# Will this change to a Trainium2 kernel pass its check?

The kernel runs 3 model parts in a row (retnet, hunyuan, clip) on the 8 cores of one Trainium2 chip. It is written with Tile and Bass and kept as a source tree under src/, which a build step joins into one file. The check builds it, runs it in the instruction-level simulator with the race detector on, and compares the outputs with a reference. The source before the change passes.

## The change

~~~diff
--- a/src/clip/attn.py
+++ b/src/clip/attn.py
@@ -24,7 +24,7 @@
     yield Cost(
         ("pe", mm(width, len(pair))), ("dve", len(groups) * dve(width, 0.1 * per_group)),
         ("act", len(groups) * act(width, 0.28)), bank="s", banks=len(groups) * per_group, hold=1,
-        needs=arrivals, rank=2, sets=("exp", l, ch.name, pair),
+        needs=arrivals, takes=("probs", len(groups), (l, ch.name, pair)), rank=2, sets=("exp", l, ch.name, pair),
     )
     banks = []
     for heads in groups:
@@ -91,7 +91,8 @@
     yield Cost(
         ("pe", mm(cols, tiles) * 1.15), *([("act", act(cut * cols, 0.1))] if cut else []),
         ("dve", 0.1 + (tiles - cut) * cols * 0.0006), bank="t",
-        needs=[("probs", l, ch.name, pair)], rank=2, sets=("pt", l, ch.name, pair),
+        needs=[("probs", l, ch.name, pair)], takes=("pt", 1, (l, ch.name, pair)), frees=("probs", (l, ch.name, pair)),
+        rank=2, sets=("pt", l, ch.name, pair),
     )
     ps = k.bank("t", [P, tiles, cols], BF)
     pt = k.scratch("pt", [P, tiles, cols], BF)
@@ -104,7 +105,8 @@
     nc.vector.tensor_copy(pt[:, cut:], ps[:, cut:])
     yield Cost(
         ("pe", mm(cols, tiles) * 1.15), ("act", act(s.n, 0.15)), ("dve", dve(s.n)), bank="mm",
-        needs=[("pt", l, ch.name, pair)] + [("v", l, c.name) for c in CHUNKS[: ch.index + 1]], rank=2,
+        needs=[("pt", l, ch.name, pair)] + [("v", l, c.name) for c in CHUNKS[: ch.index + 1]],
+        frees=("pt", (l, ch.name, pair)), rank=2,
         sets=("attended", l, ch.name) if pair == PAIRS[-1] else None,
     )
     rows = HD * len(pair)
--- a/src/clip/config.py
+++ b/src/clip/config.py
@@ -79,7 +79,7 @@
         self.ranks = {}
         self.events = {}
         self.marks = [(0.0, None)]
-        self.norms = set()
+        self.ring_sizes = {"probs": ROTATING["probs"][1], "pt": ROTATING["pt"][1], "ln": 2}
         self.mark = None
         self.now = 0.0
     def rank(self, engine):
--- a/src/clip/layer.py
+++ b/src/clip/layer.py
@@ -7,8 +7,12 @@
 from src.clip.norm import add_bias, layer_norm, reduce_partials
 from src.clip.output import finish
 from src.clip.plan import BLOCK, PRIORITY
-from src.clip.project import line_up, make_attention_tiles, project_k, project_out, project_q, project_v
-from src.clip.sends import RINGS, RINGS_KV, all_gather, open_exchanges, scatter_partials, send_cost, swap
+from src.clip.project import (
+    line_up, make_attention_tiles, make_kv_tiles, project_k, project_out, project_q, project_v,
+)
+from src.clip.sends import (
+    RINGS, RINGS_KV, all_gather, kv_exchanges, open_exchanges, scatter_partials, send_cost, swap,
+)
 from src.clip.start import first_norm, first_residual, make_picks
 from src.clip.vectors import spread_first_gains, spread_rest
 def make_stream_tiles(k):
@@ -25,10 +29,10 @@
     for l in range(LAYERS):
         yield from line_up(k, ch, l)
         yield from project_k(k, ch, l)
-        yield send_cost(("k", l, name), ch, RINGS_KV)
+        yield send_cost(("k", l, name), ch, RINGS_KV, needs=())
         swap(k, ch, l, 0)
         yield from project_v(k, ch, l)
-        yield send_cost(("v", l, name), ch, RINGS_KV)
+        yield send_cost(("v", l, name), ch, RINGS_KV, needs=())
         swap(k, ch, l, 1)
         yield from project_q(k, ch, l)
         yield from attend(k, ch, l)
@@ -63,16 +67,19 @@
             for i in range(2 * s.n // P):
                 places[s.row0 // P + i] = k.tokens[ch.name], i * P // DIES
     return places
+def early_exchanges(k):
+    make_kv_tiles(k)
+    return kv_exchanges(k, 0)
 def prepare(k):
     k.rank(k.nc.tensor)
     make_picks(k)
     spread_first_gains(k)
 def before(k, steps, left):
     yield from steps
-    yield Cost(("pool", 0.5), sets=("open",), rank=0)
-    open_exchanges(k, left)
-    yield Cost(("pool", 0.5), sets=("left",), lag=12.0, rank=0)
-    left.send(k.block)
+    yield Cost(("pool", 1.2), sets=("open",), rank=0)
+    open_exchanges(k)
+    yield Cost(("pool", 0.5), needs=[("v", 0, "b")], sets=("left",), lag=12.0, rank=0)
+    left.send(k.first_block)
     yield Cost(("dma", 0.5), needs=[("left",)], rank=0)
     left.store()
 def both_layers(k, arrivals, steps, left):
--- a/src/clip/norm.py
+++ b/src/clip/norm.py
@@ -3,7 +3,7 @@
 from src.common.names import ACT, ALU, BF, P, each, spread
 from src.common.norm import RSQRT_SCALE, centred, feature_sum, mean_square, rsqrt_bits
 from src.common.planner import Cost, act, dve, mm
-from src.clip.config import CHUNKS, DIM, EPS, GROUP, MT, VECTORS
+from src.clip.config import DIM, EPS, GROUP, MT, VECTORS
 from src.clip.sends import slot
 def rsqrt(k, v, name):
     rows, n = v.shape
@@ -18,10 +18,8 @@
     cols = MT * no
     x, h = k.t[f"x_{ch.name}"], k.t[f"h{'am'[which]}_{ch.name}"]
     gain, bias = k.col(("g_a", "g_m")[which], l), k.col(("b_a", "b_m")[which], l)
-    turn = (2 * l + which) * len(CHUNKS) + ch.index
-    before = [("normed", turn - 2)] if turn - 2 in k.norms else []
-    k.norms.add(turn)
-    yield Cost(("act", act(cols)), ("pe", 0.35), join=True, bank="t", keep=True, needs=before, rank=1)
+    key = l, which, ch.name
+    yield Cost(("act", act(cols)), ("pe", 0.35), join=True, bank="t", keep=True, takes=("ln", 1, key), rank=1)
     xb = k.scratch("ln_x", [P, MT, no], BF)
     nc.scalar.copy(xb[:], x[:])
     ps = sum_bank(k, xb, no)
@@ -38,7 +36,7 @@
     yield Cost(("pool", 0.1 + cols / 500), rank=1)
     cg = k.scratch("ln_cg", [P, MT, no])
     nc.gpsimd.tensor_tensor(cg[:], c[:], each(gain, no), op=ALU.mult)
-    yield Cost(("dve", 2 * dve(cols * 1.1)), join=True, rank=1, sets=("normed", turn))
+    yield Cost(("dve", 2 * dve(cols * 1.1)), join=True, frees=("ln", key), rank=1)
     nc.vector.scalar_tensor_tensor(cg[:], spread(rstd, 1, MT), RSQRT_SCALE, cg[:], op0=ALU.mult, op1=ALU.mult)
     k.block.release(slot("h", ch))
     own = h[:, bass.ds(k.rank(nc.vector), 1), :, :].rearrange("p o m t -> p (o m) t")
--- a/src/clip/project.py
+++ b/src/clip/project.py
@@ -4,8 +4,22 @@
 from src.common.planner import Cost, act, mm
 from src.clip.config import CHUNKS, GROUP, HD, LAYERS, MT, QKV, tile_groups
 from src.clip.loads import K4_COPY, Q4
-from src.clip.sends import slot
+from src.clip.sends import kv_block, slot
 QUADRANTS = "other quadrants of the PSUM bank"
+def make_kv_tiles(k):
+    for l in range(LAYERS):
+        for ch in CHUNKS:
+            k.tile(f"koth{l}_{ch.name}", [P, 3, ch.n], BF)
+            for i, s in enumerate(ch.subs):
+                if s.n == P:
+                    k.tile(f"voth{l}_{ch.name}{i}", [P, QKV], BF)
+        k.tile(f"v_tail{l}", [P, QKV], BF)
+    k.v_tiles = lambda ch, s, l: v_tiles(k, ch, s, l)
+def v_tiles(k, ch, s, l):
+    i = ch.subs.index(s)
+    if s.n == P:
+        return k.t[f"vown_{ch.name}{i}"][:], k.t[f"voth{l}_{ch.name}{i}"][:], False
+    return k.t[f"v_tail{l}"][0:HD, :], k.t[f"v_tail{l}"][HD:P, :], True
 def make_attention_tiles(k):
     nc = k.nc
     for ch in CHUNKS:
@@ -13,24 +27,11 @@
         k.tile(f"q_{ch.name}", [P, 3, n], BF)
         k.tile(f"kown_{ch.name}", [P, 3, n], BF)
         k.tile(f"mix_{ch.name}", [P, 3, n], BF)
-        nc.gpsimd.memset(k.t[f"kown_{ch.name}"][HD:P, 2, :], 0.0)
-        nc.gpsimd.memset(k.t[f"mix_{ch.name}"][HD:P, 2, :], 0.0)
         for i, s in enumerate(ch.subs):
             if s.n == P:
                 k.tile(f"vown_{ch.name}{i}", [P, QKV], BF)
-        for l in range(LAYERS):
-            k.tile(f"koth{l}_{ch.name}", [P, 3, n], BF)
-            for i, s in enumerate(ch.subs):
-                if s.n == P:
-                    k.tile(f"voth{l}_{ch.name}{i}", [P, QKV], BF)
-    for l in range(LAYERS):
-        k.tile(f"v_tail{l}", [P, QKV], BF)
-    def v_tiles(ch, s, l):
-        i = ch.subs.index(s)
-        if s.n == P:
-            return k.t[f"vown_{ch.name}{i}"][:], k.t[f"voth{l}_{ch.name}{i}"][:], False
-        return k.t[f"v_tail{l}"][0:HD, :], k.t[f"v_tail{l}"][HD:P, :], True
-    k.v_tiles = v_tiles
+        nc.gpsimd.memset(k.t[f"kown_{ch.name}"][HD:P, 2, :], 0.0)
+        nc.gpsimd.memset(k.t[f"mix_{ch.name}"][HD:P, 2, :], 0.0)
 def slots(ap, s):
     return ap.rearrange("p (r t) -> p r t", r=GROUP)[:, :, s.at : s.at + s.own]
 def attention_input(k, ch, l):
@@ -58,7 +59,8 @@
     q, kown = k.t[f"q_{ch.name}"], k.t[f"kown_{ch.name}"]
     for i in range(2):
         yield from project(k, ch, l, "w_k", i * P, needs=[("cols", 1)])
-        k.block.release(slot("k", ch, l - 1))
+        if l:
+            kv_block(k, l - 1).release(slot("k", ch, l - 1))
         k.mark = nc.scalar.activation(kown[:, i, :], k.ps[:], ACT.Identity, bias=k.col("b_k01", l)[:, i : i + 1])
     bias = k.col("b_qk4", l)
     if l:
@@ -79,7 +81,8 @@
         needs = [("w_v", l), *read_by_all(l - 1)]
         yield Cost(("pe", mm(QKV, MT)), ("act", act(QKV, 0.1)), bank="mm", needs=needs, rank=3)
         w = k.w["w_v", l]
-        k.block.release(slot("v", ch, l - 1))
+        if l:
+            kv_block(k, l - 1).release(slot("v", ch, l - 1))
         own, _, _ = k.v_tiles(ch, s, l)
         ps = k.bank("mm", [s.n, QKV])
         hv = k.t[f"hv_{ch.name}"]
--- a/src/clip/sends.py
+++ b/src/clip/sends.py
@@ -2,18 +2,20 @@
 from src.common.exchange import numbered
 from src.common.handover import rows_to_rank0
 from src.common.planner import Cost
-from src.clip.config import CHUNKS, LAYERS, P, run_index
-def open_exchanges(k, left):
-    landing = [k.t["yall"], left.rows]
-    for ch in CHUNKS:
-        landing += [k.t[f"{n}{w}_{ch.name}"] for n in ("h", "recv") for w in ("a", "m")]
-        for l in range(LAYERS):
-            landing += sum(kv_landing(k, ch, l), [])
+from src.clip.config import CHUNKS, P, run_index
+def kv_exchanges(k, l):
+    landing = sum((part for ch in CHUNKS for part in kv_landing(k, ch, l)), [])
+    return landing, [slot(kind, ch, l) for kind in "kv" for ch in CHUNKS]
+def open_exchanges(k):
     n = len(CHUNKS)
-    kinds = numbered(h=n, part=n, out=n, k=LAYERS * n, v=LAYERS * n)
-    k.block = k.exchange.open(landing, kinds + [left.slot], reads=3, alternate_barrier_sems=True)
-def send_cost(event, ch, rings):
-    return Cost(("pool", 0.25), ("ring", rings * ch.n / P), join=True, needs=[("open",)], sets=event, lag=LATENCY, rank=0)
+    landing, slots = kv_exchanges(k, 1)
+    landing += [k.t["yall"]] + [k.t[f"{n}{w}_{ch.name}"] for ch in CHUNKS for n in ("h", "recv") for w in ("a", "m")]
+    slots = numbered(h=n, part=n, out=n) + slots
+    k.block = k.exchange.open(landing, slots, reads=3, settle=False, alternate_barrier_sems=True)
+def kv_block(k, l):
+    return k.block if l else k.first_block
+def send_cost(event, ch, rings, needs=(("open",),)):
+    return Cost(("pool", 0.25), ("ring", rings * ch.n / P), join=True, needs=needs, sets=event, lag=LATENCY, rank=0)
 LATENCY = 3.0
 RINGS, RINGS_KV = 1.3, 1.6
 def slot(kind, ch, l=0):
@@ -26,11 +28,10 @@
     keys = [(k.t[f"kown_{ch.name}"][:], k.t[f"koth{l}_{ch.name}"][:])]
     return keys, [k.v_tiles(ch, s, l)[:2] for s in ch.subs]
 def kv_landing(k, ch, l):
-    keys, values = kv_moves(k, ch, l)
-    whole = [k.t[f"v_tail{l}"][:] if k.v_tiles(ch, s, l)[2] else v for s, (_, v) in zip(ch.subs, values)]
-    return [b for _, b in keys], whole
+    values = [k.t[f"voth{l}_{ch.name}{i}" if s.n == P else f"v_tail{l}"] for i, s in enumerate(ch.subs)]
+    return [k.t[f"koth{l}_{ch.name}"][:]], [v[:] for v in values]
 def swap(k, ch, l, which):
-    swap_dies(k.block, slot("kv"[which], ch, l), kv_moves(k, ch, l)[which], kv_landing(k, ch, l)[which])
+    swap_dies(kv_block(k, l), slot("kv"[which], ch, l), kv_moves(k, ch, l)[which], kv_landing(k, ch, l)[which])
 def collect_output(k, ch):
     yall, src = k.t["yall"], k.t[f"y_{ch.name}"]
     def places(me):
--- a/src/common/exchange.py
+++ b/src/common/exchange.py
@@ -4,24 +4,30 @@
 def numbered(**counts):
     return [f"{name}{i}" for name, n in counts.items() for i in range(n)]
 class Exchange:
-    RING = 25
+    RING = 36
     def __init__(self, tc):
-        self.tc, self.block = tc, None
+        self.tc, self.block, self.unsettled = tc, None, []
     def open_first(self, landing, slot):
         return self.open(landing, numbered(unused=self.RING - 1) + [slot])
-    def open(self, landing, slots, reads=0, **how):
-        self.close()
+    def open(self, landing, slots, reads=0, settle=True, **how):
+        self.close(settle)
         stack = ExitStack()
         assert len(slots) + reads <= self.RING, "the ring is too small"
         landing = [t[:] for t in landing]
         cc = stack.enter_context(self.tc.collective(replica_groups=CHIP, shared_outs=landing, sems=len(slots) + reads, **how))
         self.block = Block(self.tc, cc, stack, slots)
         return self.block
-    def close(self):
+    def close(self, settle=True):
         if self.block is not None:
-            self.block.settle(0)
+            self.unsettled.append(self.block)
+            if settle:
+                self.settle()
             self.block.stack.close()
             self.block = None
+    def settle(self):
+        for block in self.unsettled:
+            block.settle(0)
+        self.unsettled = []
 class Block:
     def __init__(self, tc, cc, stack, slots):
         self.tc, self.cc, self.stack = tc, cc, stack
--- a/src/common/memory.py
+++ b/src/common/memory.py
@@ -16,7 +16,7 @@
 place("retnet", "retnet.sends", y=3072)
 place("hunyuan", "retnet.keep", w_o_a=16896, own=4096)
 place("hunyuan", "retnet.w_o", heads=11264, memx=4096, gap=512, hT=16896)
-place("hunyuan", "retnet.w_o", gathered=16896, part=8448)
+place("hunyuan", "retnet.w_o", gathered=16896, part=14080)
 place("hunyuan", "hunyuan.part", w_o_b=14080, spare=1792)
 place("hunyuan", "hunyuan.w_mod01", xn=11264)
 place("hunyuan", "retnet.rows", x=24576)
@@ -33,14 +33,14 @@
 place("hunyuan", "hunyuan.w_o_a", w_up=16896)
 place("hunyuan", "hunyuan.w_cq", w_mod345=16896)
 place("hunyuan", "hunyuan.w_cq", w_down=16896, gate=5632, hid=9216, recv=16896)
+place("hunyuan", "hunyuan.gate", part_b=2816)
 place("clip", "hunyuan.own", tokens_a=2816, **{"hunyuan.o_a": 1280})
 place("clip", "hunyuan.w_up", xn=7680)
 place("clip", "hunyuan.w_up", late=15744, **{"hunyuan.o_b": 1152})
 place("clip", "hunyuan.gathered", h0=6400, hid=6400, x=3200)
 place("clip", "hunyuan.part", hm=6400, mix=2048, own=5120)
 place("clip", "hunyuan.spare", cols=1792)
-place("clip", "hunyuan.w_down", w_up=25600, w_down=25600, other=7680, smask=10240, pt=4096)
-place("clip", "hunyuan.middle", probs=8960, y=7680)
+place("clip", "hunyuan.w_down", w_up=25600, w_down=25600, smask=10240, pt=4096, y=7680, other=7680, probs=8960)
 place("clip", "hunyuan.text", recv=9600, temp=4224)
 place("clip", "hunyuan.kept_a", w_qkv=20480, masks=2560, rows=960, tokens_bc=7680, yall=15360, ha=6400)
 place("clip", "clip.tokens_bc", w_o=7680)
@@ -61,10 +61,10 @@
     "hunyuan cross": "fixed h.w_o_a h.w_o_b h.w_cq h.w_co_a h.w_co_b h.cross h.second h.kept_a h.kept_b h.gathered",
     "hunyuan up": """
         fixed h.w_up h.gathered h.part h.w_down h.gate h.hid h.recv h.t4 h.xb h.u3 h.second h.kept_b
-        c.tokens_a c.w_qkv c.masks c.rows c.tokens_bc c.cols""",
+        c.tokens_a c.w_qkv c.masks c.rows c.tokens_bc c.cols c.other""",
     "hunyuan down": """
-        fixed h.o_a h.o_b h.part h.w_down h.hid h.recv h.t4 h.second h.kept_b
-        c.tokens_a c.w_qkv c.masks c.rows c.tokens_bc c.cols""",
+        fixed h.o_a h.o_b h.part h.w_down h.part_b h.hid h.recv h.t4 h.second h.kept_b
+        c.tokens_a c.w_qkv c.masks c.rows c.tokens_bc c.cols c.other""",
     "clip start": """
         fixed h.o_a h.o_b c.xn c.tokens_a c.h0 c.hid c.x c.hm c.mix c.own c.cols c.other c.w_qkv c.masks c.rows
         c.tokens_bc c.yall c.ha""",
--- a/src/common/planner.py
+++ b/src/common/planner.py
@@ -2,11 +2,12 @@
 class Cost:
     def __init__(
         self, *ops, join=False, side=False, bank=None, banks=1, hold=None, keep=False, free=False,
-        needs=(), sets=None, lag=0.0, rank=5,
+        needs=(), sets=None, lag=0.0, takes=None, frees=None, rank=5,
     ):
         self.ops, self.join, self.side, self.hold = ops, join, side, hold
         self.bank, self.banks, self.keep, self.free = bank, banks, keep, free
         self.needs, self.sets, self.lag, self.rank = needs, sets, lag, rank
+        self.takes, self.frees = takes, frees
 def mm(n, count=1):
     return count * (n / 2000 + 0.0025)
 def act(n, fixed=0.17):
@@ -26,6 +27,21 @@
         self.warm = self.warm or self.busy > self.HIGH
         self.end = start + took
         return took
+class TileRings:
+    def __init__(self, sizes):
+        self.sizes, self.made, self.live = sizes, {}, set()
+    def has_room(self, takes):
+        ring, n, _ = takes
+        made = self.made.get(ring, [])
+        first = len(made) - self.sizes[ring]
+        return not any((ring, key) in self.live for key in made[max(first, 0):max(first + n, 0)])
+    def step(self, cost):
+        if cost.takes:
+            ring, n, key = cost.takes
+            self.made.setdefault(ring, []).extend([key] * n)
+            self.live.add((ring, key))
+        if cost.frees:
+            self.live.discard(cost.frees)
 class Stream:
     def __init__(self, name, gen, priority):
         self.name, self.gen, self.priority = name, gen, priority
@@ -39,13 +55,13 @@
 def run(k, gens, priority, block):
     clock = dict.fromkeys(("pe", "act", "dve", "pool", "dma", "ring"), 0.0)
     banks = {tag: [[0.0, int(n)] for n in numbers] for tag, numbers in k.bank.plan.items()}
-    events, array = k.events, ArrayClock()
+    events, array, rings = k.events, ArrayClock(), TileRings(k.ring_sizes)
     streams = [Stream(n, g, i) for i, (n, g) in enumerate(gens)]
     while True:
         options = []
         for s in streams:
             c = s.cost
-            if c is None or any(e not in events for e in c.needs):
+            if c is None or any(e not in events for e in c.needs) or c.takes and not rings.has_room(c.takes):
                 continue
             at = max([s.done + HOP if c.join or c.side else s.ready, *(events[e] for e in c.needs)])
             if not c.side:
@@ -86,6 +102,7 @@
         if c.sets:
             events[c.sets] = t + c.lag
         k.marks.append((t, None))
+        rings.step(c)
         s.cost = next(s.gen, None)
         s.index += 1
         k.marks[-1] = (t, k.mark)
--- a/src/hunyuan/config.py
+++ b/src/hunyuan/config.py
@@ -29,11 +29,12 @@
     "x1b": "kept_a", "mixT": "kept_a", "qT": "heads", "kT": "heads", "V": "heads", "hT": "hT",
     "qc": "second", "cT": "second", "x2rows": "second", "rall": "second", "x2tok": "second", "cAll": "gathered",
     "mix2": "cross", "x2b": "cross", "csq": "cross", "gate": "gate", "hid": "hid", "xb": "xb", "recv": "recv",
+    "part_a": "part", "part_b": "part_b",
     "": "kept_b",
 }
 ROTATING = {
     "xh": ("xn", 4), "pt": ("pt", 3), "mix": ("mix", 2), "u": ("kept_a", 2), "p": ("cross", 2), "cpt": ("cross", 2),
-    "q2": ("cross", 2), "part": ("part", 3), "u3": ("u3", 3), "t4": ("t4", 2),
+    "q2": ("cross", 2), "u3": ("u3", 3), "t4": ("t4", 2),
     **{name: ("kept_b", 2) for name in ("sq", "rec", "cneg", "crec")}, "lnst": ("kept_b", 3), "z": ("kept_b", 3),
     **{name: ("kept_b", 4) for name in ("ss", "zn", "neg", "negb")},
 }
--- a/src/hunyuan/ffn.py
+++ b/src/hunyuan/ffn.py
@@ -5,6 +5,7 @@
 from src.common.norm import centred, feature_sum, rsqrt_ln
 from src.common.order import scoped
 from src.hunyuan.config import D, HALF, HT, KT, NT, OWN, RUN, SL
+SENT = "sent"
 @scoped
 def centre(L):
     nc = L.nc
@@ -21,6 +22,7 @@
     feature_sum(nc, var[:], L.ones[:], [L.csq[:, :, m, :] for m in range(KT)])
     rsqrt_ln(nc, L.rstd[:], var[:], 1.0 / D, L.eps)
 def alloc_ffn(L):
+    L.part = {}
     L.hid = L.tile("hid", [128, HT, NT, 128], BF)
     L.o = [area.tile("o", [128, SL], BF) for area in (L.areas["o_a"], L.areas["o_b"]) for _ in range(NT // 2)]
 @scoped
@@ -90,12 +92,15 @@
 @scoped
 def down_matmul(L, tt):
     nc = L.nc
-    part = L.scratch("part", [128, D], BF)
+    part = L.part[tt] = L.tile(f"part_{'ab'[tt == NT - 1]}", [128, D], BF)
     for c0, c1 in ((0, 512), (512, 1024), (1024, D)):
         d = L.bank("dn", [128, 512])
         product(nc, d[:, 0:c1 - c0], [(L.hid[:, ht, tt, :], L.wdn.row(ht)[:, c0:c1]) for ht in range(HT)])
         nc.scalar.copy(part[:, c0:c1], d[:, 0:c1 - c0])
-    L.block.broadcast(L.recv[tt][:], part[:], f"part{tt}", rearrange="R p (S n) -> S p R n", sizes={"n": SL})
+    to_owners = dict(rearrange="R p (S n) -> S p R n", sizes={"n": SL})
+    L.block.broadcast(L.recv[tt][:], part[:], f"part{tt}", read=SENT, **to_owners)
+def parts_sent(L):
+    L.block.wait_reads(SENT, NT, L.part.values())
 @scoped
 def down_finish(L, tt, on_pe=False):
     nc = L.nc
--- a/src/hunyuan/layer.py
+++ b/src/hunyuan/layer.py
@@ -9,8 +9,8 @@
     text_norm, text_share, text_turn, turn_mix2,
 )
 from src.hunyuan.ffn import (
-    alloc_ffn, centre, deviation, down_finish, down_matmul, gate_rows, hand_rows, own_gate, prepare_up, residual_rows,
-    split_gate, up_first, up_second,
+    SENT, alloc_ffn, centre, deviation, down_finish, down_matmul, gate_rows, hand_rows, own_gate, parts_sent,
+    prepare_up, residual_rows, split_gate, up_first, up_second,
 )
 from src.hunyuan.loads import load_cross, load_down, load_ffn, load_wo
 from src.hunyuan.mod import finish_mod, share_mod2, share_mod345
@@ -96,7 +96,7 @@
     up_first(L, lambda: residual_rows(L))
 def open_last(L, landing, slots):
     L.recv = [L.tile("recv", [128, 8, SL], BF) for _ in range(NT)]
-    L.block = L.exchange.open([*L.recv, *landing], numbered(part=NT) + slots, reads=NT)
+    L.block = L.exchange.open([*L.recv, *landing], numbered(part=NT) + [SENT, *slots], reads=NT)
 def down(L, tokens):
     for ht in range(HT):
         up_second(L, ht)
@@ -104,8 +104,10 @@
     for tt in range(NT):
         if tt >= 2:
             down_finish(L, tt - 2)
+        down_matmul(L, tt)
+        if tt >= 2:
             hand_rows(L, tt - 2, tokens.get(tt - 2))
-        down_matmul(L, tt)
+    parts_sent(L)
 def last_steps(L, tokens, arrived):
     for tt, cost, event in ((NT - 2, ("dve", 2.6), {"sets": arrived, "lag": 4.0}), (NT - 1, ("pe", 0.8), {})):
         yield Cost(cost, ("dve", 0.8), needs=[("part", tt)], rank=0, **event)
--- a/src/schedule.py
+++ b/src/schedule.py
@@ -67,10 +67,14 @@
 def hunyuan_to_clip(h, c):
     clip_loads.prefetch(c)
     tokens = clip.token_tiles(c, hunyuan.D)
-    hunyuan.open_last(h, list(c.tokens.values()), [f"rows{t}" for t in tokens])
+    landing, slots = clip.early_exchanges(c)
+    left = LeftOver(h.program, [o[:] for o in h.o], h.out)
+    landing += [*c.tokens.values(), left.rows]
+    hunyuan.open_last(h, landing, [f"rows{t}" for t in tokens] + slots + [left.slot])
+    c.first_block = h.block
     clip.prepare(c)
     hunyuan.down(h, tokens)
     arrivals = {("rows", "a"): 0.0, ("rows", "b"): 5.0, ("part", 4): 4.0, ("part", 5): 8.0}
     last = hunyuan.last_steps(h, tokens, ("rows", "c"))
-    clip.both_layers(c, arrivals, last, LeftOver(h.program, [o[:] for o in h.o], h.out))
+    clip.both_layers(c, arrivals, last, left)
 
~~~

## Review

The change moves memory places in src/common/memory.py, keeps collectives unsettled in src/common/exchange.py and adds tile rings to the planner. The places of the moved areas decide the memory hazards. Where does src/common/memory.py put part, gate, other, probs, y and pt, and in which phases do they live?

~~~text
$ cat -n src/common/memory.py | sed -n '1,80p'
1	END = 212832
2	AREAS = {"fixed": (0, 512)}
3	def place(layer, on, **sizes):
4	    at = AREAS[on][0] if isinstance(on, str) else on
5	    for name, size in sizes.items():
6	        AREAS[name if "." in name else f"{layer}.{name}"] = at, size
7	        at += size
8	place("retnet", 512, keep=20960)
9	place("retnet", 21504, w_o=16384, w_up=16384, landing=49152, small=2112, sends=5728, xts=24672, proj=56320, cycle=8192, attn=12288)
10	place("retnet", "retnet.landing", own_rows=1344, ga8=704, xown=22528, xr=16384, cs=3072, gap=3072, zero=1024, squares=1024)
11	place("retnet", "retnet.landing", part=24576, rows=24576)
12	place("retnet", "retnet.xts", xT=12288, xall=12384)
13	place("retnet", "retnet.xts", w_down=12288)
14	place("retnet", "retnet.proj", **{"hunyuan.w_mod01": 11264}, x1=4096)
15	place("retnet", 160512, recv=24576, tail=24704)
16	place("retnet", "retnet.sends", y=3072)
17	place("hunyuan", "retnet.keep", w_o_a=16896, own=4096)
18	place("hunyuan", "retnet.w_o", heads=11264, memx=4096, gap=512, hT=16896)
19	place("hunyuan", "retnet.w_o", gathered=16896, part=8448)
20	place("hunyuan", "hunyuan.part", w_o_b=14080, spare=1792)
21	place("hunyuan", "hunyuan.w_mod01", xn=11264)
22	place("hunyuan", "retnet.rows", x=24576)
23	place("hunyuan", "retnet.xall", w_qkv=11616)
24	place("hunyuan", "retnet.small", work=24640, middle=16896, text=13824, kept_a=32800, kept_b=21248)
25	place("hunyuan", "hunyuan.work", lead=8288, pt=13824, mix=2112)
26	place("hunyuan", "retnet.w_down", w_mod2=8288)
27	place("hunyuan", "hunyuan.work", cross=24640)
28	place("hunyuan", "hunyuan.work", t4=7168, xb=10688, u3=4608)
29	place("hunyuan", "hunyuan.text", memT=4096, w_ckv=5632, early=1920, m01=1024)
30	place("hunyuan", "hunyuan.text", second=13824)
31	place("hunyuan", "retnet.landing", w_cq=30976, w_co_a=16896)
32	place("hunyuan", "hunyuan.middle", w_co_b=14080)
33	place("hunyuan", "hunyuan.w_o_a", w_up=16896)
34	place("hunyuan", "hunyuan.w_cq", w_mod345=16896)
35	place("hunyuan", "hunyuan.w_cq", w_down=16896, gate=5632, hid=9216, recv=16896)
36	place("clip", "hunyuan.own", tokens_a=2816, **{"hunyuan.o_a": 1280})
37	place("clip", "hunyuan.w_up", xn=7680)
38	place("clip", "hunyuan.w_up", late=15744, **{"hunyuan.o_b": 1152})
39	place("clip", "hunyuan.gathered", h0=6400, hid=6400, x=3200)
40	place("clip", "hunyuan.part", hm=6400, mix=2048, own=5120)
41	place("clip", "hunyuan.spare", cols=1792)
42	place("clip", "hunyuan.w_down", w_up=25600, w_down=25600, other=7680, smask=10240, pt=4096)
43	place("clip", "hunyuan.middle", probs=8960, y=7680)
44	place("clip", "hunyuan.text", recv=9600, temp=4224)
45	place("clip", "hunyuan.kept_a", w_qkv=20480, masks=2560, rows=960, tokens_bc=7680, yall=15360, ha=6400)
46	place("clip", "clip.tokens_bc", w_o=7680)
47	STAGES = {
48	    "retnet start": """
49	        fixed r.keep r.w_o r.w_up r.own_rows r.ga8 r.xown r.xr r.cs r.gap r.zero r.squares r.xT r.xall r.proj r.cycle r.attn""",
50	    "retnet attention": "fixed r.keep r.w_o r.w_up r.landing r.small r.sends r.w_down r.xall r.proj r.cycle r.attn",
51	    "retnet ffn": """
52	        fixed r.keep r.w_o r.w_up r.landing r.small r.sends r.w_down r.x1 r.recv r.tail
53	        h.w_mod01 h.w_qkv h.early h.m01""",
54	    "retnet rows": """
55	        fixed r.keep r.part r.rows r.small r.y r.w_down r.x1 r.recv r.tail
56	        h.m01 h.xn h.w_qkv h.heads h.hT h.early""",
57	    "hunyuan heads": """
58	        fixed h.hT h.own h.heads h.memx h.m01 h.xn h.x h.w_qkv h.early h.w_mod2 h.w_ckv h.kept_a h.kept_b""",
59	    "hunyuan attention": """
60	        fixed h.w_o_a h.own h.heads h.memx h.m01 h.w_o_b h.pt h.mix h.w_co_b h.memT h.w_ckv h.kept_a h.kept_b""",
61	    "hunyuan cross": "fixed h.w_o_a h.w_o_b h.w_cq h.w_co_a h.w_co_b h.cross h.second h.kept_a h.kept_b h.gathered",
62	    "hunyuan up": """
63	        fixed h.w_up h.gathered h.part h.w_down h.gate h.hid h.recv h.t4 h.xb h.u3 h.second h.kept_b
64	        c.tokens_a c.w_qkv c.masks c.rows c.tokens_bc c.cols""",
65	    "hunyuan down": """
66	        fixed h.o_a h.o_b h.part h.w_down h.hid h.recv h.t4 h.second h.kept_b
67	        c.tokens_a c.w_qkv c.masks c.rows c.tokens_bc c.cols""",
68	    "clip start": """
69	        fixed h.o_a h.o_b c.xn c.tokens_a c.h0 c.hid c.x c.hm c.mix c.own c.cols c.other c.w_qkv c.masks c.rows
70	        c.tokens_bc c.yall c.ha""",
71	    "clip": """
72	        fixed h.o_a h.o_b c.late c.h0 c.hid c.x c.hm c.mix c.own c.cols c.w_up c.w_down c.other c.smask c.pt c.probs
73	        c.y c.recv c.temp c.w_qkv c.masks c.rows c.w_o c.yall c.ha""",
74	}
75	def check(stage, names):
76	    full = {"r": "retnet", "h": "hunyuan", "c": "clip"}
77	    spans = [(*AREAS[".".join(full.get(part, part) for part in name.split("."))], name) for name in names.split()]
78	    spans.sort()
79	    for (at, size, name), (start, _, other) in zip(spans, [*spans[1:], (END, 0, "the end")]):
80	        assert at % 32 == 0 and at + size <= start, (stage, name, other)
~~~

src/common/exchange.py is the second file at the centre of the change, since settling may now be delayed past a later collective. How do open, close, settle, release, broadcast and wait_reads work before the change?

~~~text
$ cat -n src/common/exchange.py | sed -n '1,58p'
1	from contextlib import ExitStack
2	from src.common.arms import ARMS, Me, popcount
3	from src.common.names import CHIP, CORES, ENG
4	def numbered(**counts):
5	    return [f"{name}{i}" for name, n in counts.items() for i in range(n)]
6	class Exchange:
7	    RING = 25
8	    def __init__(self, tc):
9	        self.tc, self.block = tc, None
10	    def open_first(self, landing, slot):
11	        return self.open(landing, numbered(unused=self.RING - 1) + [slot])
12	    def open(self, landing, slots, reads=0, **how):
13	        self.close()
14	        stack = ExitStack()
15	        assert len(slots) + reads <= self.RING, "the ring is too small"
16	        landing = [t[:] for t in landing]
17	        cc = stack.enter_context(self.tc.collective(replica_groups=CHIP, shared_outs=landing, sems=len(slots) + reads, **how))
18	        self.block = Block(self.tc, cc, stack, slots)
19	        return self.block
20	    def close(self):
21	        if self.block is not None:
22	            self.block.settle(0)
23	            self.block.stack.close()
24	            self.block = None
25	class Block:
26	    def __init__(self, tc, cc, stack, slots):
27	        self.tc, self.cc, self.stack = tc, cc, stack
28	        self.slot = dict(zip(slots, cc.sems))
29	        self.reads = list(cc.sems[len(slots):])
30	        self.reading = []
31	    def broadcast(self, dst, src, slot, alone=False, read=None, **pattern):
32	        cc, pattern = self.cc, pattern or {"repeat": "R p f -> S p R f"}
33	        local = None if read is None else self.slot[read]
34	        inc = cc.remote_dma_broadcast_einops(dst, src, remote_sem=self.slot[slot], local_sem=local, **pattern)
35	        cc.wait_inc(self.slot[slot], inc, acquire=[dst], block_collective=alone)
36	        return cc.last_trigger
37	    def wait_reads(self, slot, count, sources):
38	        inc = count * self.tc.nc.gpsimd.remote_dma_broadcast_local_sem_inc
39	        self.cc.wait_inc(self.slot[slot], inc, acquire_for_writing=[t[:] for t in sources], block_collective=True)
40	    def send(self, slot, build, mask, sources, landing, increments, receivers=range(CORES)):
41	        self.settle(len(self.reads) - 1)
42	        arrived, read = self.slot[slot], self.reads[0]
43	        self.reads.append(self.reads.pop(0))
44	        for arm in self.tc.SwitchCoreId([ENG.Pool], n=ARMS):
45	            me = Me(arm, arrived)
46	            self.cc.remote_dma_fused(build(me), local_sem=read)
47	            if len(receivers) < CORES and me.core in receivers:
48	                self.cc.wait_inc(arrived, increments, acquire=landing)
49	        self.reading.append((slot, read, popcount(mask), sources))
50	        if len(receivers) == CORES:
51	            self.cc.wait_inc(arrived, increments, acquire=landing)
52	    def settle(self, left):
53	        while len(self.reading) > left:
54	            _, read, count, sources = self.reading.pop(0)
55	            self.cc.wait_inc(read, count, acquire_for_writing=sources, block_collective=True)
56	    def release(self, slot):
57	        while any(pending[0] == slot for pending in self.reading):
58	            self.settle(len(self.reading) - 1)
~~~

src/common/memory.py lines 19 and 40 put part and clip own from 38400 and 46848, so a part of 14080 bytes now reaches into own; src/common/exchange.py lines 13 and 22 settled a block before the next opened. Where in lib does the collective take its semaphores and wait for a closed block?

~~~text
$ grep -rnE 'def collective|shared_outs|block_collective|alternate_barrier_sems|acquire_for_writing|def wait_inc|last_trigger' lib/concourse
(library or docs, not printed)
~~~

The grep did not show where semaphores are taken; in lib/concourse/tile.py it pointed to lines 607 to 678, a contract for collectives covering waits, sources and alternate barrier sets. What does that contract demand on exit, and on reuse of semaphores while sends of a closed collective are unwaited?

~~~text
$ cat -n lib/concourse/tile.py | sed -n '590,669p'
(library or docs, not printed)
~~~

In lib/concourse/tile.py, lines 612 to 615 have the ready signal wait, among other things, until the slots being taken have reached what was announced on them up to then, settled arrivals excepted; lines 655 and 666 ask for an executed wait for everything sent on a local_sem slot ahead of a signal by which a source may be overwritten from elsewhere. Does the docstring of wait_inc in lib/concourse/tile.py settle whether a wait may be announced after the block is closed?

~~~text
$ cat -n lib/concourse/tile.py | sed -n '748,827p'
(library or docs, not printed)
~~~

Lines 760 to 764 of lib/concourse/tile.py let a wait come after its block has closed while no later collective has its token or takes that slot, and on trn2 in some further cases; line 791 calls a check for a slot in two hands. The hazards are a ring of 36 shared by two blocks, sends and waits on a closed block, part sources under hm, mix and own, rotating probs and pt, and landing tiles of other. src/clip/config.py sets areas and ROTATING counts, and holds the norms set that the change replaces. Which tiles lie in the areas own, other, hm, mix, cols and y, and with what rotation?

~~~text
$ cat -n src/clip/config.py | sed -n '1,80p'
1	from dataclasses import dataclass
2	from src.common.arena import GivenBanks
3	from src.common.names import P
4	from src.common.program import Stages
5	LAYERS = 2
6	DIM = 1280
7	MT = DIM // P
8	GROUP = 4
9	DIES = 2
10	HEADS = 20 // GROUP
11	HD = 64
12	QKV = HEADS * HD
13	FT = 5120 // GROUP // P
14	BLK = 16
15	EPS = 1e-05
16	QK_SCALE = 0.125
17	MASKED = -1e30
18	_TP = ("core_b", "hbm")
19	def input_shard_spec():
20	    cols = (None, None, _TP)
21	    return {
22	        "w_q": cols, "w_k": cols, "w_v": cols, "w_up": cols,
23	        "b_q": (None, _TP), "b_k": (None, _TP), "b_v": (None, _TP), "b_up": (None, _TP),
24	        "w_o": (None, _TP, None), "w_down": (None, _TP, None),
25	    }
26	@dataclass(frozen=True)
27	class Sub:
28	    n: int
29	    row0: int
30	    at: int
31	    q0: int
32	    @property
33	    def own(self) -> int:
34	        return self.n // GROUP
35	@dataclass(frozen=True)
36	class Chunk:
37	    name: str
38	    index: int
39	    subs: tuple
40	    @property
41	    def n(self) -> int:
42	        return sum(s.n for s in self.subs)
43	    @property
44	    def own(self) -> int:
45	        return self.n // GROUP
46	CHUNKS = (
47	    Chunk("a", 0, (Sub(128, 0, 0, 0),)),
48	    Chunk("b", 1, (Sub(128, 256, 0, 0),)),
49	    Chunk("c", 2, (Sub(64, 512, 0, 0),)),
50	)
51	RUNS = tuple(s for ch in CHUNKS for s in ch.subs)
52	def run_index(s):
53	    return RUNS.index(s)
54	AREA_OF = {
55	    "ha_": "ha", "hm_": "hm", "recv": "recv", "yall": "yall", "x_": "x", "q_": "own", "kown": "own", "mix_": "mix",
56	    "vown": "own", "koth": "other", "voth": "other", "v_tail": "other", "y_": "y", "mask": "masks", "w_o": "w_o",
57	    "w_up": "w_up", "w_down": "w_down", "w_": "w_qkv", "part_": "h0", "hid_": "hid", "xn_": "xn", "": "cols",
58	}
59	ROTATING = {
60	    "probs": ("probs", 7, 1280), "smask": ("smask", 4, 2560), "pt": ("pt", 2, 2048), "rowmax": ("temp", 8, 32),
61	    "tanh": ("late", 2, 2048), "up_z": ("late", 2, 2048), "ln_c": ("late", 2, 1280), "ln_cg": ("late", 2, 1280),
62	    "x_out": ("late", 3, 640), "ln_x": ("temp", 2, 640), "ln_sq": ("temp", 2, 640),
63	    **{n: ("temp", 2, 128) for n in ("ln_var", "rs_y", "rs_r", "rs_p")},
64	    "fn_stats": ("cols", 2, 96), **{n: ("cols", 2, 32) for n in ("fn_mv", "fn_var")},
65	    "first_raw": ("rows", 1, 64), **{f"vec_rows{i}": ("rows", 1, 256) for i in range(3)},
66	}
67	VECTORS = {
68	    "g_a": (0, 0, MT), "b_a": (0, 20, MT),
69	    "b_o": (1, 0, MT), "b_q01": (1, 20, 2), "b_k01": (1, 24, 2), "b_qk4": (1, 28, 1),
70	    "b_v01": (1, 30, 2), "b_v4": (1, 34, 1),
71	    "g_m": (2, 0, MT), "b_m": (2, 20, MT), "b_up": (2, 40, MT), "b_down": (2, 60, MT),
72	}
73	TABLE_ROWS = (40, 36, 80)
74	class Layer(Stages):
75	    def __init__(self, program, ins, out):
76	        super().__init__(program, "clip", ins, out, AREA_OF, ROTATING, ("tokens_a", "tokens_bc"))
77	        self.bank = GivenBanks(self.arena, "clip")
78	        self.w = {}
79	        self.ranks = {}
80	        self.events = {}
~~~

src/clip/config.py lines 54 to 66 put koth, voth and v_tail in other, kown, vown and q in own, with probs 7 deep and pt 2 deep. The file of the feed-forward part in src/hunyuan shows where part and gate are read. In src/hunyuan/ffn.py, who reads gate and where is the part broadcast?

~~~text
$ cat -n src/hunyuan/ffn.py | sed -n '22,101p'
22	    rsqrt_ln(nc, L.rstd[:], var[:], 1.0 / D, L.eps)
23	def alloc_ffn(L):
24	    L.hid = L.tile("hid", [128, HT, NT, 128], BF)
25	    L.o = [area.tile("o", [128, SL], BF) for area in (L.areas["o_a"], L.areas["o_b"]) for _ in range(NT // 2)]
26	@scoped
27	def prepare_up(L):
28	    nc = L.nc
29	    s3, L.bup = L.tile("s3", [128, KT, 2], BF), L.tile("bup", [128, HT])
30	    split(nc, s3, L.modT[:, KT:2 * KT])
31	    bps = L.bank("bup", [128, HT, 2])
32	    for kt in range(KT):
33	        cols = [L.wup.row(kt)[:, 128 * ht:128 * ht + 128] for ht in range(HT)]
34	        accumulate(nc, [(bps[:, ht, :], w, s3[:, kt, :], ht == kt == 0, kt == KT - 1) for ht, w in enumerate(cols)])
35	        nc.vector.tensor_scalar(L.wup.row(kt), L.wup.row(kt), L.modT[:, 2 * KT + kt:2 * KT + kt + 1], None, ALU.mult)
36	    nc.vector.tensor_reduce(L.bup[:], bps[:], AX.X, ALU.add)
37	    nc.vector.tensor_tensor(L.bup[:], L.bup[:], L.vecT[:, L.vcol["b_up"]:L.vcol["b_up"] + HT], ALU.add)
38	def split_gate(L):
39	    L.gate = L.tile("gate", [128, D])
40	    L.m5 = L.tile("m5", [128, KT, 2], BF)
41	    split(L.nc, L.m5, L.modT[:, 3 * KT:4 * KT])
42	@scoped
43	def gate_rows(L, g):
44	    nc = L.nc
45	    n = min(4, KT - g)
46	    ps = L.bank("gate", [128, 4, 128])
47	    for i in range(n):
48	        product(nc, ps[:, i, :], [(L.m5[:, g + i, j:j + 1].to_broadcast([128, 128]), L.ident[:]) for j in range(2)])
49	    nc.scalar.copy(L.gate[:, 128 * g:128 * (g + n)], ps[:, 0:n, :].rearrange("p a b -> p (a b)"))
50	@scoped
51	def own_gate(L):
52	    pid = L.program.rank(L.nc.scalar)
53	    L.gsl = L.tile("gsl", [128, SL])
54	    L.nc.scalar.copy(L.gsl[:], L.gate[:, bass.ds(pid * SL, SL)])
55	@scoped
56	def residual_rows(L):
57	    nc = L.nc
58	    gb = L.tile("gb5", [128, KT])
59	    b0 = L.vcol["b_down"]
60	    nc.vector.tensor_tensor(gb[:], L.modT[:, 3 * KT:4 * KT], L.vecT[:, b0:b0 + KT], ALU.mult)
61	    xb = L.tile("xb", [128, KT, OWN], BF)
62	    nc.vector.tensor_tensor(xb[:], L.x2T[:], each(gb[:], OWN), ALU.add)
63	    for m0, m1 in ((0, 6), (6, KT)):
64	        tp = L.bank("x2", [128, 8, 128], BF)
65	        turn(nc, tp, [xb[:, m, :] for m in range(m0, m1)], L.ident)
66	        nc.scalar.copy(L.x2rows[:, 128 * m0:128 * m1], tp[0:OWN, 0:m1 - m0, :].rearrange("p a b -> p (a b)"))
67	    L.block.broadcast(L.x2tok[:], L.x2rows[:], "x2", rearrange="R (t j) (S n) -> S (R j) t n", sizes={"j": 16, "n": SL})
68	def up_pair(L, hf, ht, kt):
69	    return L.wup.row(kt)[:, 128 * ht:128 * ht + 128], L.cAll[hf][:, :, kt, :]
70	def up_finish(L, up, hf, ht):
71	    nc = L.nc
72	    u = L.scratch("u3", [128, 8, HALF])
73	    nc.vector.tensor_tensor(u[:], up[:], L.rall[:, :, HALF * hf:HALF * hf + HALF], ALU.mult)
74	    dst = L.hid[:, ht, 3 * hf:3 * hf + 3, :].rearrange("p i (r j) -> p r i j", r=8)
75	    nc.scalar.activation(dst, u[:].rearrange("p r (i j) -> p r i j", j=16), ACT.Gelu_apprx_tanh, bias=L.bup[:, ht:ht + 1])
76	@scoped
77	def up_first(L, meanwhile):
78	    ups = [L.bank("up", [128, 8, HALF]) for _ in range(HT)]
79	    for kt in range(KT):
80	        for ht in range(HT):
81	            product(L.nc, ups[ht][:], [up_pair(L, 0, ht, kt)], opens=kt == 0, closes=kt == KT - 1)
82	    meanwhile()
83	    for ht in range(HT):
84	        up_finish(L, ups[ht], 0, ht)
85	@scoped
86	def up_second(L, ht):
87	    up = L.bank("up", [128, 8, HALF])
88	    product(L.nc, up[:], [up_pair(L, 1, ht, kt) for kt in range(KT)])
89	    up_finish(L, up, 1, ht)
90	@scoped
91	def down_matmul(L, tt):
92	    nc = L.nc
93	    part = L.scratch("part", [128, D], BF)
94	    for c0, c1 in ((0, 512), (512, 1024), (1024, D)):
95	        d = L.bank("dn", [128, 512])
96	        product(nc, d[:, 0:c1 - c0], [(L.hid[:, ht, tt, :], L.wdn.row(ht)[:, c0:c1]) for ht in range(HT)])
97	        nc.scalar.copy(part[:, c0:c1], d[:, 0:c1 - c0])
98	    L.block.broadcast(L.recv[tt][:], part[:], f"part{tt}", rearrange="R p (S n) -> S p R n", sizes={"n": SL})
99	@scoped
100	def down_finish(L, tt, on_pe=False):
101	    nc = L.nc
~~~

src/hunyuan/ffn.py line 93 shows part as a rotating scratch. In src/clip/layer.py, when are clip's hm, mix, own and other tiles made against the part sends and the openings?

~~~text
$ cat -n src/clip/layer.py | sed -n '14,86p'
14	def make_stream_tiles(k):
15	    for ch in CHUNKS:
16	        for which in ("a", "m"):
17	            k.tile(f"h{which}_{ch.name}", [P, GROUP, MT, ch.own], BF)
18	            k.tile(f"recv{which}_{ch.name}", [P, GROUP - 1, MT, ch.own], BF)
19	    k.tile("yall", [P, len(RUNS), DIES, DIM], BF)
20	def chunk_stream(k, ch):
21	    name = ch.name
22	    yield from first_norm(k, ch)
23	    yield from first_residual(k, ch)
24	    yield from add_bias(k, ch, 0, "b_o")
25	    for l in range(LAYERS):
26	        yield from line_up(k, ch, l)
27	        yield from project_k(k, ch, l)
28	        yield send_cost(("k", l, name), ch, RINGS_KV)
29	        swap(k, ch, l, 0)
30	        yield from project_v(k, ch, l)
31	        yield send_cost(("v", l, name), ch, RINGS_KV)
32	        swap(k, ch, l, 1)
33	        yield from project_q(k, ch, l)
34	        yield from attend(k, ch, l)
35	        yield from project_out(k, ch, l)
36	        yield send_cost(("po", l, name), ch, RINGS)
37	        scatter_partials(k, ch, "a")
38	        yield from reduce_partials(k, ch, "a", ("po", l, name))
39	        yield from layer_norm(k, ch, l, 1)
40	        yield send_cost(("hm", l, name), ch, RINGS)
41	        all_gather(k, ch, "m")
42	        yield from add_bias(k, ch, l, "b_down")
43	        yield from ffn_up(k, ch, l, ("hm", l, name))
44	        yield from ffn_down(k, ch, l)
45	        yield send_cost(("pd", l, name), ch, RINGS)
46	        scatter_partials(k, ch, "m")
47	        yield from reduce_partials(k, ch, "m", ("pd", l, name))
48	        if l + 1 < LAYERS:
49	            yield from layer_norm(k, ch, l + 1, 0)
50	            yield send_cost(("ha", l + 1, name), ch, RINGS)
51	            all_gather(k, ch, "a")
52	            yield from add_bias(k, ch, l + 1, "b_o")
53	            yield Cost(("pool", 0.0), needs=[("ha", l + 1, name)])
54	    yield from finish(k, ch)
55	def token_tiles(k, columns):
56	    k.tokens = {}
57	    for ch, area in zip(CHUNKS, ("tokens_a", "tokens_bc", "tokens_bc")):
58	        k.tokens[ch.name] = k.areas[area].tile("tokens", [P, CORES, columns // CORES], BF)
59	    places = {}
60	    for ch in CHUNKS:
61	        k.t[f"rows_{ch.name}"] = k.tokens[ch.name][0 : ch.n].rearrange("p r f -> p (r f)")[:, 0:DIM]
62	        for s in ch.subs:
63	            for i in range(2 * s.n // P):
64	                places[s.row0 // P + i] = k.tokens[ch.name], i * P // DIES
65	    return places
66	def prepare(k):
67	    k.rank(k.nc.tensor)
68	    make_picks(k)
69	    spread_first_gains(k)
70	def before(k, steps, left):
71	    yield from steps
72	    yield Cost(("pool", 0.5), sets=("open",), rank=0)
73	    open_exchanges(k, left)
74	    yield Cost(("pool", 0.5), sets=("left",), lag=12.0, rank=0)
75	    left.send(k.block)
76	    yield Cost(("dma", 0.5), needs=[("left",)], rank=0)
77	    left.store()
78	def both_layers(k, arrivals, steps, left):
79	    make_stream_tiles(k)
80	    make_attention_tiles(k)
81	    k.events.update({(kind, 0): 0.0 for kind in ("w_k", "w_v", "w_q")})
82	    k.events.update({("vec", i): 0.0 for i in (1, 2)})
83	    k.events.update(arrivals)
84	    streams = [("w", weight_stream(k)), ("h", before(k, steps, left))]
85	    streams += [(ch.name, chunk_stream(k, ch)) for ch in CHUNKS]
86	    run(k, streams + [("v", spread_rest(k))], PRIORITY, BLOCK)
~~~

src/clip/layer.py lines 55 to 65 give five row slots, so 6+1+5+6+1+6 = 25 slots in the first block and 9+6+3 = 18 in the second, and seven of the ring of 36 are shared: part0 to part5 and SENT. In src/clip/attn.py, can a stream hold probs while it waits for more room?

~~~text
$ cat -n src/clip/attn.py | sed -n '77,134p'
77	    rows = done[0][2]
78	    nc.vector.reciprocal(stats[0:rows, 3, :], stats[0:rows, 2, :])
79	    for i, ((pr, heads, rows, _), (_, _, _, mx)) in enumerate(zip(done, tiles)):
80	        if i:
81	            nc.scalar.activation(pr[0:rows, :width], pr[0:rows, :width], ACT.Copy, scale=mx[0:rows, 3:4])
82	        else:
83	            nc.vector.tensor_scalar(pr[0:rows, :width], pr[0:rows, :width], mx[0:rows, 3:4], None, op0=ALU.mult)
84	def mix(k, ch, l, pair, s, done):
85	    nc = k.nc
86	    mixed = k.t[f"mix_{ch.name}"]
87	    runs = key_runs(ch, s)
88	    tiles = sum(2 * r.n for _, r in runs) // P
89	    cols = s.n * len(pair)
90	    cut = tiles // 2 if cols * tiles > 512 else 0
91	    yield Cost(
92	        ("pe", mm(cols, tiles) * 1.15), *([("act", act(cut * cols, 0.1))] if cut else []),
93	        ("dve", 0.1 + (tiles - cut) * cols * 0.0006), bank="t",
94	        needs=[("probs", l, ch.name, pair)], rank=2, sets=("pt", l, ch.name, pair),
95	    )
96	    ps = k.bank("t", [P, tiles, cols], BF)
97	    pt = k.scratch("pt", [P, tiles, cols], BF)
98	    at = 0
99	    for pr, heads, rows, _ in done:
100	        turn(nc, ps[:, :, at : at + rows], [pr[0:rows, kt * P : (kt + 1) * P] for kt in range(tiles)], k.ident)
101	        at += rows
102	    if cut:
103	        nc.scalar.copy(pt[:, 0:cut], ps[:, 0:cut])
104	    nc.vector.tensor_copy(pt[:, cut:], ps[:, cut:])
105	    yield Cost(
106	        ("pe", mm(cols, tiles) * 1.15), ("act", act(s.n, 0.15)), ("dve", dve(s.n)), bank="mm",
107	        needs=[("pt", l, ch.name, pair)] + [("v", l, c.name) for c in CHUNKS[: ch.index + 1]], rank=2,
108	        sets=("attended", l, ch.name) if pair == PAIRS[-1] else None,
109	    )
110	    rows = HD * len(pair)
111	    out = k.bank("mm", [rows, cols])
112	    values = []
113	    for c, r in runs:
114	        own, oth, half = k.v_tiles(c, r, l)
115	        values += [k.t[f"v_tail{l}"][:]] if half else [own, oth]
116	    cols_of = slice(pair[0] * HD, pair[0] * HD + rows)
117	    product(nc, out[:], [(values[kt][:, cols_of], pt[:, kt, :]) for kt in range(tiles)])
118	    bias = k.col("b_v4", l) if pair == PAIRS[-1] else k.col("b_v01", l)[:, pair[0] // 2 : pair[0] // 2 + 1]
119	    for i in range(len(pair)):
120	        half = slice(i * HD, (i + 1) * HD)
121	        src = out[half, i * s.n : (i + 1) * s.n].rearrange("p (r t) -> p r t", r=GROUP)
122	        dst = slots(mixed[half, pair[0] // 2, :], s)
123	        if i:
124	            beside(k.tc, nc.vector.tensor_scalar(dst, src, bias[half], None, op0=ALU.add), k.mark, QUADRANTS)
125	        else:
126	            k.mark = nc.scalar.activation(dst, src, ACT.Identity, bias=bias[half])
127	def attend(k, ch, l):
128	    (s,) = ch.subs
129	    made = {pair: [] for pair in PAIRS}
130	    yield from scores(k, ch, l, PAIRS[0], s, made[PAIRS[0]])
131	    for before, pair in zip(PAIRS, PAIRS[1:]):
132	        yield from scores(k, ch, l, pair, s, made[pair])
133	        yield from mix(k, ch, l, before, s, made[before])
134	    yield from mix(k, ch, l, PAIRS[-1], s, made[PAIRS[-1]])
~~~

src/clip/attn.py lines 127 to 134 let a stream hold one pair of probs while it takes the next. src/clip/project.py makes the kown, vown and mix tiles and writes the keys and values. Which kv waits precede each write in layer 1?

~~~text
$ cat -n src/clip/project.py | sed -n '9,88p'
9	def make_attention_tiles(k):
10	    nc = k.nc
11	    for ch in CHUNKS:
12	        n = ch.n
13	        k.tile(f"q_{ch.name}", [P, 3, n], BF)
14	        k.tile(f"kown_{ch.name}", [P, 3, n], BF)
15	        k.tile(f"mix_{ch.name}", [P, 3, n], BF)
16	        nc.gpsimd.memset(k.t[f"kown_{ch.name}"][HD:P, 2, :], 0.0)
17	        nc.gpsimd.memset(k.t[f"mix_{ch.name}"][HD:P, 2, :], 0.0)
18	        for i, s in enumerate(ch.subs):
19	            if s.n == P:
20	                k.tile(f"vown_{ch.name}{i}", [P, QKV], BF)
21	        for l in range(LAYERS):
22	            k.tile(f"koth{l}_{ch.name}", [P, 3, n], BF)
23	            for i, s in enumerate(ch.subs):
24	                if s.n == P:
25	                    k.tile(f"voth{l}_{ch.name}{i}", [P, QKV], BF)
26	    for l in range(LAYERS):
27	        k.tile(f"v_tail{l}", [P, QKV], BF)
28	    def v_tiles(ch, s, l):
29	        i = ch.subs.index(s)
30	        if s.n == P:
31	            return k.t[f"vown_{ch.name}{i}"][:], k.t[f"voth{l}_{ch.name}{i}"][:], False
32	        return k.t[f"v_tail{l}"][0:HD, :], k.t[f"v_tail{l}"][HD:P, :], True
33	    k.v_tiles = v_tiles
34	def slots(ap, s):
35	    return ap.rearrange("p (r t) -> p r t", r=GROUP)[:, :, s.at : s.at + s.own]
36	def attention_input(k, ch, l):
37	    return k.t[f"ha_{ch.name}" if l else f"h0_{ch.name}"]
38	def line_up(k, ch, l):
39	    yield Cost(("pool", 0.1 + MT * ch.n / 1200), join=True, rank=2)
40	    h = attention_input(k, ch, l)
41	    hv = k.reuse(f"hv_{ch.name}", [P, MT, ch.n], BF, f"hid_{ch.name}")
42	    for s in ch.subs:
43	        src = h[:, :, :, s.at : s.at + s.own].rearrange("p r m t -> p m r t")
44	        dst = hv[:, :, s.q0 : s.q0 + s.n].rearrange("p m (r t) -> p m r t", r=GROUP)
45	        k.nc.gpsimd.tensor_copy(dst, src)
46	def read_by_all(l):
47	    return [("attended", l, ch.name) for ch in CHUNKS] if l >= 0 else []
48	def project(k, ch, l, weight, cols, rows=P, needs=(), **more):
49	    n = ch.n
50	    h = attention_input(k, ch, l)
51	    needs = [(weight, l), *needs, *read_by_all(l - 1)]
52	    yield Cost(("pe", mm(n, MT)), ("act", act(n, 0.19)), bank="mm", needs=needs, rank=3, **more)
53	    w = k.w[weight, l]
54	    ps = k.ps = k.bank("mm", [rows, n])
55	    product(k.nc, ps[:], [(w.row(m)[:, cols : cols + rows], h[:, :, m, :]) for m in range(MT)])
56	def project_k(k, ch, l):
57	    nc = k.nc
58	    q, kown = k.t[f"q_{ch.name}"], k.t[f"kown_{ch.name}"]
59	    for i in range(2):
60	        yield from project(k, ch, l, "w_k", i * P, needs=[("cols", 1)])
61	        k.block.release(slot("k", ch, l - 1))
62	        k.mark = nc.scalar.activation(kown[:, i, :], k.ps[:], ACT.Identity, bias=k.col("b_k01", l)[:, i : i + 1])
63	    bias = k.col("b_qk4", l)
64	    if l:
65	        if ch is CHUNKS[0]:
66	            yield Cost(("dve", 0.3), needs=[("w_k", l), ("w_q", l)], rank=3, sets=("w_k4", l))
67	            (wq,), (wk,) = k.w["w_q", l].tiles, k.w["w_k", l].tiles
68	            nc.vector.tensor_copy(wq[:, :, K4_COPY : K4_COPY + HD], wk[:, :, Q4:QKV])
69	        yield from project(k, ch, l, "w_q", Q4, needs=[("w_k4", l)])
70	        lower = nc.scalar.activation(q[0:HD, 2, :], k.ps[0:HD], ACT.Identity, bias=bias[0:HD])
71	        upper = nc.vector.tensor_scalar(kown[0:HD, 2, :], k.ps[HD:P], bias[HD:P], None, op0=ALU.add)
72	        beside(k.tc, upper, lower, QUADRANTS)
73	    else:
74	        yield from project(k, ch, l, "w_k", Q4, rows=HD)
75	        nc.scalar.activation(kown[0:HD, 2, :], k.ps[:], ACT.Identity, bias=k.t["b_k4"][:, l : l + 1])
76	def project_v(k, ch, l):
77	    nc = k.nc
78	    for s in ch.subs:
79	        needs = [("w_v", l), *read_by_all(l - 1)]
80	        yield Cost(("pe", mm(QKV, MT)), ("act", act(QKV, 0.1)), bank="mm", needs=needs, rank=3)
81	        w = k.w["w_v", l]
82	        k.block.release(slot("v", ch, l - 1))
83	        own, _, _ = k.v_tiles(ch, s, l)
84	        ps = k.bank("mm", [s.n, QKV])
85	        hv = k.t[f"hv_{ch.name}"]
86	        product(nc, ps[:], [(hv[:, m, s.q0 : s.q0 + s.n], w.row(m)) for m in range(MT)])
87	        k.mark = nc.scalar.copy(own, ps[:])
88	def project_q(k, ch, l):
~~~

src/clip/project.py line 51 holds layer 1's project steps in the planner until every chunk has attended in layer 0. Which lines of src/clip still name LAYERS, norms, v_tiles or a block, so that a dropped import or attribute could fail?

~~~text
$ grep -rnE 'LAYERS|norms|v_tiles|\.block\b|return f"|first_block|scratch\("ln_|"picks?|tile\(.*(mask|first|h0)' src/clip
src/clip/sends.py:5:from src.clip.config import CHUNKS, LAYERS, P, run_index
src/clip/sends.py:10:        for l in range(LAYERS):
src/clip/sends.py:13:    kinds = numbered(h=n, part=n, out=n, k=LAYERS * n, v=LAYERS * n)
src/clip/sends.py:14:    k.block = k.exchange.open(landing, kinds + [left.slot], reads=3, alternate_barrier_sems=True)
src/clip/sends.py:20:    return f"{kind}{l * len(CHUNKS) + ch.index}"
src/clip/sends.py:22:    gather_on_die(k.block, slot("h", ch), k.t[f"h{which}_{ch.name}"])
src/clip/sends.py:24:    scatter_on_die(k.block, slot("part", ch), k.t[f"part_{ch.name}"], k.t[f"recv{which}_{ch.name}"])
src/clip/sends.py:27:    return keys, [k.v_tiles(ch, s, l)[:2] for s in ch.subs]
src/clip/sends.py:30:    whole = [k.t[f"v_tail{l}"][:] if k.v_tiles(ch, s, l)[2] else v for s, (_, v) in zip(ch.subs, values)]
src/clip/sends.py:33:    swap_dies(k.block, slot("kv"[which], ch, l), kv_moves(k, ch, l)[which], kv_landing(k, ch, l)[which])
src/clip/sends.py:40:    rows_to_rank0(k.block, places, [src[:]], [yall[:, run_index(s)] for s in ch.subs], slot("out", ch))
src/clip/norm.py:22:    before = [("normed", turn - 2)] if turn - 2 in k.norms else []
src/clip/norm.py:23:    k.norms.add(turn)
src/clip/norm.py:25:    xb = k.scratch("ln_x", [P, MT, no], BF)
src/clip/norm.py:29:    c = k.scratch("ln_c", [P, MT, no])
src/clip/norm.py:31:    sq = k.scratch("ln_sq", [P, MT, no], BF)
src/clip/norm.py:35:    var = k.scratch("ln_var", [P, no])
src/clip/norm.py:39:    cg = k.scratch("ln_cg", [P, MT, no])
src/clip/norm.py:43:    k.block.release(slot("h", ch))
src/clip/config.py:5:LAYERS = 2
src/clip/config.py:82:        self.norms = set()
src/clip/layer.py:4:from src.clip.config import CHUNKS, DIES, DIM, GROUP, LAYERS, MT, RUNS
src/clip/layer.py:25:    for l in range(LAYERS):
src/clip/layer.py:48:        if l + 1 < LAYERS:
src/clip/layer.py:75:    left.send(k.block)
src/clip/start.py:11:        pick = k.tile(f"pick{n}", [n, n // GROUP], BF)
src/clip/start.py:22:    pick = k.t[f"pick{ch.n}"][:]
src/clip/project.py:5:from src.clip.config import CHUNKS, GROUP, HD, LAYERS, MT, QKV, tile_groups
src/clip/project.py:21:        for l in range(LAYERS):
src/clip/project.py:26:    for l in range(LAYERS):
src/clip/project.py:28:    def v_tiles(ch, s, l):
src/clip/project.py:33:    k.v_tiles = v_tiles
src/clip/project.py:61:        k.block.release(slot("k", ch, l - 1))
src/clip/project.py:82:        k.block.release(slot("v", ch, l - 1))
src/clip/project.py:83:        own, _, _ = k.v_tiles(ch, s, l)
src/clip/project.py:98:    k.block.release(slot("part", ch))
src/clip/attn.py:114:        own, oth, half = k.v_tiles(c, r, l)
src/clip/vectors.py:7:from src.clip.config import BLK, DIES, FT, GROUP, HD, LAYERS, MASKED, MT, TABLE_ROWS, VECTORS
src/clip/vectors.py:25:    mask = k.tile("mask_run", [P, 512 + P])
src/clip/vectors.py:44:    k.nc.vector.tensor_copy(k.tile("first_cols", [P, 2, MT])[:], k.t["first_raw"][:])
(43 lines in all)
~~~

The last printed result of src/clip shows names still in use, while the area table of hunyuan decides where part_a falls. In src/hunyuan/config.py, does any earlier key of the table match part_a or part_b before the empty key, and what is D?

~~~text
$ cat -n src/hunyuan/config.py | sed -n '1,46p'
1	from src.common.arena import Banks
2	from src.common.matmul import warm
3	from src.common.names import EVERY
4	from src.common.program import Stages
5	T, D, H, E = 768, 1408, 16, 88
6	KT = D // 128
7	NT = T // 128
8	M_TXT, D_TXT = 256, 1024
9	HID = 6144 // 8
10	HT = HID // 128
11	SL = D // 8
12	OWN = T // 8
13	HALF = OWN // 2
14	RUN = 16
15	SCALE = 0.106600358
16	EPS = 1e-6
17	def input_shard_spec():
18	    cols, rows, vec = (None, EVERY), (EVERY, None), (EVERY,)
19	    return {
20	        "cond": cols, "w_mod": rows,
21	        "w_q": cols, "w_k": cols, "w_v": cols, "b_q": vec, "b_k": vec, "b_v": vec,
22	        "w_ck": cols, "w_cv": cols, "b_ck": vec, "b_cv": vec,
23	        "w_up": cols, "b_up": vec, "w_down": rows,
24	    }
25	AREA_OF = {
26	    "cond": "early", "b01": "early", "bqkv": "early", "sil": "early", "part01": "early",
27	    "hrows": "early", "m01": "m01", "mod01": "m01", "own": "own", "memx": "memx", "memT": "memT", "wckv": "w_ckv",
28	    "Kall": "kept_a", "Vall": "kept_a", "mixg": "kept_a", "kc": "kept_a", "vc": "kept_a", "x1T": "kept_a",
29	    "x1b": "kept_a", "mixT": "kept_a", "qT": "heads", "kT": "heads", "V": "heads", "hT": "hT",
30	    "qc": "second", "cT": "second", "x2rows": "second", "rall": "second", "x2tok": "second", "cAll": "gathered",
31	    "mix2": "cross", "x2b": "cross", "csq": "cross", "gate": "gate", "hid": "hid", "xb": "xb", "recv": "recv",
32	    "": "kept_b",
33	}
34	ROTATING = {
35	    "xh": ("xn", 4), "pt": ("pt", 3), "mix": ("mix", 2), "u": ("kept_a", 2), "p": ("cross", 2), "cpt": ("cross", 2),
36	    "q2": ("cross", 2), "part": ("part", 3), "u3": ("u3", 3), "t4": ("t4", 2),
37	    **{name: ("kept_b", 2) for name in ("sq", "rec", "cneg", "crec")}, "lnst": ("kept_b", 3), "z": ("kept_b", 3),
38	    **{name: ("kept_b", 4) for name in ("ss", "zn", "neg", "negb")},
39	}
40	PLACED = "w_o_a w_o_b w_mod01 w_mod2 w_mod345 w_qkv w_cq w_co_a w_co_b w_up w_down o_a o_b"
41	class Layer(Stages):
42	    def __init__(self, program, ins, out):
43	        super().__init__(program, "hunyuan", ins, out, AREA_OF, ROTATING, PLACED.split())
44	        self.bank = Banks(self.arena, "hunyuan")
45	    def warm_pe(self, n):
46	        warm(self.nc, self.bank("warm", [128, 512])[:], self.wide[:, 0:128], self.wide[:], n)
~~~

part_a misses part01 in the area table, D is 1408, NT is 6, and LAYERS remains in use in src/clip/sends.py at lines 5, 10 and 13, which the change replaces. Still open are the planner's head-of-line wait on probs and the total of semaphores. Does the changed kernel pass its check?

## Verdict

1. The change sends layer 0 keys and values on hunyuan's last block, settles that block late, moves memory and models rings in the planner.
2. Slots: the first block takes 6+1+5+6+1+6 = 25, the second 9+6+3 = 18. On 36 semaphores 43-36 = 7 are shared: part0 to part5 and SENT. The parts are announced at each broadcast and SENT is waited on in down, so the ready signal waits them out (tile.py 612-615). Late waits for kv, left and reads fall on unshared slots; the second block, opened with alternate_barrier_sems, likely has another token, so lines 760-762 allow them.
3. Memory: part is 38400 to 52480, five tiles of 2816; part_b lies on gate, last read in own_gate. SENT is waited on before both_layers makes hm, mix and own tiles. other is 127488 to 135168, past u3's end at 125888 and below second at 144960, so early arrivals meet no tile listed for hunyuan up or down.
4. Layer 1 overwrites kown and vown after read_by_all(0) and a release on the first block.
5. src/clip/project.py line 98 releases the part slot on k.block, no longer forced behind open by the kv sends. Open likely comes first: part 5 arrives at 8.0, while attention follows a lag of 3.0 after k and v.
6. Open: a planner stall where a stream's own probs head the ring of 7, and the semaphore total; both likely harmless.

Forecast: passes.

## The check

~~~text
tile_stack_retnet_hunyuan_clip_b.py: 50 modules, 2976 lines
Relative error of output 0 in the simulator: 4.580e-03
Relative error of output 1 in the simulator: 5.367e-03
Relative error of output 2 in the simulator: 6.757e-03
1 passed
~~~

## What the pass rests on

The check passed with errors of 4.580e-03, 5.367e-03 and 6.757e-03, so the forecast held. The waits that keep layer 1's kown and vown writes behind layer 0's sends now hang on naming the first block, which is no longer settled at the opening. Does the kernel fail if both releases look in the second block instead?

Layer 0's key and value sends are recorded in first_block.reading, and the block is not settled when the second opens. Their local_sem slots give Tile no completion to track. The two releases in src/clip/project.py therefore make Pool wait for those sends before ACT and DVE rewrite kown and vown for layer 1. Sent to k.block, the releases find no pending layer 0 slot and emit no wait. The race detector should then report a data race between a layer 0 swap reading kown or vown and a layer 1 projection writing it.

~~~diff
--- a/src/clip/project.py
+++ b/src/clip/project.py
@@ -60,7 +60,7 @@
     for i in range(2):
         yield from project(k, ch, l, "w_k", i * P, needs=[("cols", 1)])
         if l:
-            kv_block(k, l - 1).release(slot("k", ch, l - 1))
+            k.block.release(slot("k", ch, l - 1))
         k.mark = nc.scalar.activation(kown[:, i, :], k.ps[:], ACT.Identity, bias=k.col("b_k01", l)[:, i : i + 1])
     bias = k.col("b_qk4", l)
     if l:
@@ -82,7 +82,7 @@
         yield Cost(("pe", mm(QKV, MT)), ("act", act(QKV, 0.1)), bank="mm", needs=needs, rank=3)
         w = k.w["w_v", l]
         if l:
-            kv_block(k, l - 1).release(slot("v", ch, l - 1))
+            k.block.release(slot("v", ch, l - 1))
         own, _, _ = k.v_tiles(ch, s, l)
         ps = k.bank("mm", [s.n, QKV])
         hv = k.t[f"hv_{ch.name}"]
~~~

The build should succeed, and the race detector should stop the run with a data race on a kown or vown tile: a layer 1 write by a compute engine against the source read of a layer 0 swap.

~~~text
tile_stack_retnet_hunyuan_clip_b.py: 50 modules, 2976 lines
Relative error of output 0 in the simulator: 4.580e-03
Relative error of output 1 in the simulator: 5.367e-03
Relative error of output 2 in the simulator: 6.757e-03
1 passed
~~~

The check passed with the same three errors, so no failure showed with the two releases on k.block; why was not printed, and another order likely covers those writes. The ring length decides whether late waits of the first block meet slots that the second has taken. Does a ring of 25, its length before the change, still carry both blocks?

RING = 36 keeps the slots on which the first block counts late away from the second block: just part0 to part5 and SENT are shared. With 25 the second block's 18 slots are the first block's slots 0 to 17, which include the layer 0 key and value slots at 12 to 17. Chunk c's value slot 17 becomes the second block's third read slot. Chunk c's swap is likely traced after the opening, so both blocks wait on one slot, and _refuse_a_slot_in_two_hands at lib/concourse/tile.py line 2148 should stop the build.

~~~diff
--- a/src/common/exchange.py
+++ b/src/common/exchange.py
@@ -4,7 +4,7 @@
 def numbered(**counts):
     return [f"{name}{i}" for name, n in counts.items() for i in range(n)]
 class Exchange:
-    RING = 36
+    RING = 25
     def __init__(self, tc):
         self.tc, self.block, self.unsettled = tc, None, []
     def open_first(self, landing, slot):
~~~

The build should be refused: an assertion should say that a collective slot is awaited after a later collective took it and that one has counted on it, with the advice to wait earlier or raise collective_sem_count.

~~~text
tile_stack_retnet_hunyuan_clip_b.py: 50 modules, 2976 lines
src/main.py:13: in tile_stack_retnet_hunyuan_clip_b_kernel
src/schedule.py:28: in schedule__run
src/schedule.py:79: in schedule__hunyuan_to_clip
src/clip/layer.py:93: in clip_layer__both_layers
src/common/planner.py:106: in common_planner__run
src/clip/layer.py:41: in clip_layer__chunk_stream
src/clip/sends.py:26: in clip_sends__scatter_partials
src/common/arms.py:38: in common_arms__scatter_on_die
src/common/exchange.py:47: in send
src/common/exchange.py:61: in settle
E   AssertionError: collective_4_88 is awaited after a later collective took it, and that one has counted on it: wait earlier, or raise collective_sem_count
1 failed
~~~

## Why

On a ring of 36, the 25 slots of hunyuan's last block and the 18 of clip's block share seven, part0 to part5 and SENT. With RING = 25 in src/common/exchange.py, clip's block takes the other's first 18, and its three read slots fall on v0 to v2. The build was refused in settle, under scatter_partials on clip's block, over collective_4_88. This bears out the ring length; the runs do not isolate the memory moves, parts_sent or the planner's rings.

The first try slipped in taking the two releases in src/clip/project.py as what kept out a race: with both on k.block the check passed, and why is not shown.

This change was refused with a ring of 25 and held with 36; the source before it held on 25, with layer 0's swaps on clip's block.

Read before the verdict: src/common/memory.py:1-80, src/common/exchange.py:1-58, lib/concourse/tile.py:590-669, lib/concourse/tile.py:748-827, src/clip/config.py:1-80, src/hunyuan/ffn.py:22-101, src/clip/layer.py:14-86, src/clip/attn.py:77-134, src/clip/project.py:9-88, src/hunyuan/config.py:1-46.
